# Will this change to a Trainium2 kernel pass its check?

The kernel runs 3 model parts in a row (bitnet, griffin, tinyllama) on the 8 cores of one Trainium2 chip. It is written with Tile and Bass and kept as a source tree under src/, which a build step joins into one file. The check builds it, runs it in the instruction-level simulator with the race detector on, and compares the outputs with a reference. The source before the change passes.

## The change

~~~diff
--- a/src/griffin/gates.py
+++ b/src/griffin/gates.py
@@ -23,32 +23,28 @@
         nc.scalar.activation(t["keep"], t["tr"], AF.Exp, scale=c, bias=c)
         nc.vector.scalar_tensor_tensor(t["minus"], t["keep"], -1.0, t["keep"], op0=OP.mult, op1=OP.mult)
         nc.vector.tensor_scalar(t["left"], t["minus"], 1.0, FLOOR, op0=OP.add, op1=OP.max)
-    def root(self):
-        self.k.nc.scalar.activation(self.t["root"], self.t["left"], AF.Sqrt)
-    def feed(self, psi, u):
+    def gate(self, psi, u):
         nc, t, i = self.k.nc, self.t, self.i
-        nc.vector.scalar_tensor_tensor(t["g1"], t["root"], 0.5, u, op0=OP.mult, op1=OP.mult)
         nc.scalar.activation(t["ti"], psi, AF.Tanh, scale=0.5, bias=self.half[:, 2 + i : 3 + i])
-        nc.vector.scalar_tensor_tensor(t["feed"], t["ti"], 1.0, t["g1"], op0=OP.add, op1=OP.mult)
+        nc.vector.scalar_tensor_tensor(t["g1"], t["ti"], 1.0, u, op0=OP.add, op1=OP.mult)
     def trail(self, out):
-        self.k.nc.vector.tensor_tensor_scan(out, self.t["keep"], self.t["feed"], 0.0, op0=OP.mult, op1=OP.add)
+        nc, t = self.k.nc, self.t
+        nc.scalar.activation(t["root"], t["left"], AF.Sqrt)
+        nc.vector.scalar_tensor_tensor(t["feed"], t["g1"], 0.5, t["root"], op0=OP.mult, op1=OP.mult)
+        nc.vector.tensor_tensor_scan(out, t["keep"], t["feed"], 0.0, op0=OP.mult, op1=OP.add)
 def recurrence(k, ex, gathered, chunks, wr, wi, u, side, prepared):
     (first, rest), mine = chunk_sources(chunks), k.tile("g_z_mine")
-    outputs = [Output(k.arena.bank("ri")[:, 0:T], w, c) for w in (wr, wi) for c in OWN_COLUMNS]
-    gates = [Gates(k, i, prepared) for i in range(2)]
-    for out in outputs[:2]:
+    outputs = [[Output(k.arena.bank("ri")[:, 0:T], w, c) for w in (wr, wi)] for c in OWN_COLUMNS]
+    for out in outputs[0]:
         out.add(k, first, False)
-    for n in range(2):
-        outputs[n].add(k, rest, True)
-        gates[n].keep(outputs[n].view)
-    for gate in gates:
-        gate.root()
-    load_table(k, 1, AF.Gelu_apprx_tanh)
-    for i in range(2):
-        outputs[2 + i].add(k, first + rest, True)
-        gates[i].feed(outputs[2 + i].view, u[i])
-        trail = k.tile(f"g_trail{i}")
-        gates[i].trail(trail[:])
+    for i, (keep, gate) in enumerate(outputs):
+        gates, trail = Gates(k, i, prepared), k.tile(f"g_trail{i}")
+        keep.add(k, first + rest if i else rest, True)
+        gates.keep(keep.view)
+        gate.add(k, first + rest if i else rest, True)
+        gates.gate(gate.view, u[i])
+        gates.trail(trail[:])
+        load_table(k, 1 + i, AF.Gelu_apprx_tanh if i else AF.Exp)
         k.nc.vector.tensor_tensor(mine[:, i, :], trail[:], side[i][:], op=OP.mult)
         ex.gather(gathered[i][:], mine[:, i, :])
 
--- a/src/griffin/layer.py
+++ b/src/griffin/layer.py
@@ -10,8 +10,7 @@
     w, x = k.stream, [y0[:, i, :] for i in range(2)]
     u, z = ([k.tile(f"g_{n}{i}") for i in range(2)] for n in "uz")
     keep_warm(k, 2.5)
-    for tiles, engine in ((range(10), "dve"), (range(10, 16), "act")):
-        branches.gain_weights(k, w["g_wu"], tiles, engine)
+    branches.gain_weights(k, w["g_wu"], range(8, 16), "dve")
     branches.gain_weights(k, w["g_wy"], range(8), "act")
     with exchange(k, u) as ex:
         rstd = Rstd(k, "g_n1", handover.rows, D)
--- a/src/griffin/plan.py
+++ b/src/griffin/plan.py
@@ -14,7 +14,7 @@
     *weight_plan("g_wd", 32, OWN, 2, 5, 10),
     ("g_rate", [P, 2], F32, 3, 7),
     ("g_half_b", [P, 4], F32, 3, 7),
-    *[(f"g_table{i}", [P, 1], F32, 6, 9) for i in range(2)],
+    *[(f"g_table{i}", [P, 1], F32, 6, 9) for i in range(3)],
     *[(f"g_sq{i}", [P, T], BF, 5, 6) for i in TWO],
     *[(f"g_x{i}", [P, 8, 1, T], BF, 5, 8) for i in TWO],
     ("g_row", [1, T], F32, 5, 6),
--- a/src/windows.py
+++ b/src/windows.py
@@ -1,13 +1,13 @@
 START, AFTER_MIX, IN_UP, IN_DOWN, IN_BRANCHES, IN_GATES, IN_OUT, IN_UP2, IN_PROJECT = range(9)
 WINDOWS = [
     ["b_wk", "b_wv", "b_wq", "b_wo"],
-    ["b_wg:4"],
-    ["b_wg:1", "b_wu", "b_wd"],
-    ["g_wu", "g_wy:1"],
-    ["g_wy:1", "g_wr"],
-    ["g_wi", "g_wo", "g_wg:2"],
-    ["g_wg:2"],
-    ["g_wup", "g_wd"],
+    ["b_wg"],
+    ["b_wu", "g_wu:1", "b_wd"],
+    ["g_wu:1", "g_wy:1"],
+    ["g_wy:1", "g_wr", "g_wi:1"],
+    ["g_wi:1", "g_wg:3", "g_wo"],
+    ["g_wg:1", "g_wup:1"],
+    ["g_wup:3", "g_wd"],
     ["t_wk", "t_wv", "t_wq", "t_kp_raw", "t_vp_raw", "t_wo", "b_ws"],
 ]
 LANDED = range(IN_UP, len(WINDOWS))
~~~

## Review

The diff narrows the gain_weights ranges for g_wu in src/griffin/layer.py, moves weight windows in src/windows.py, and adds a third g_table in src/griffin/plan.py. Which lines of src/ define or call gain_weights, load_table, weight_plan, WINDOWS, LANDED and the g_wu, g_table and chunk_sources names?

~~~text
$ grep -rnE 'gain_weights|load_table|weight_plan|WINDOWS|LANDED|g_wu\b|g_table|chunk_sources|landed|OWN_COLUMNS' src
src/griffin/gates.py:3:from src.griffin.config import OWN_COLUMNS, T, chunk_sources
src/griffin/gates.py:13:def load_table(k, n, func):
src/griffin/gates.py:14:    out = k.tile(f"g_table{n}")
src/griffin/gates.py:36:    (first, rest), mine = chunk_sources(chunks), k.tile("g_z_mine")
src/griffin/gates.py:37:    outputs = [Output(k.arena.bank("ri")[:, 0:T], w, c) for w in (wr, wi) for c in OWN_COLUMNS]
src/griffin/gates.py:46:    load_table(k, 1, AF.Gelu_apprx_tanh)
src/griffin/config.py:7:OWN_COLUMNS = [slice(i, OWN, 2) for i in range(2)]
src/griffin/config.py:9:def chunk_sources(chunks):
src/griffin/layer.py:14:        branches.gain_weights(k, w["g_wu"], tiles, engine)
src/griffin/layer.py:15:    branches.gain_weights(k, w["g_wy"], range(8), "act")
src/griffin/layer.py:18:        own_u, side = branches.branches(k, ex, u, handover.chunks, rstd, w["g_wu"], w["g_wy"], conv)
src/griffin/layer.py:20:    gates.load_table(k, 0, AF.Exp)
src/griffin/plan.py:3:from src.common.stream import weight_plan
src/griffin/plan.py:7:    *weight_plan("g_wu", 16, OWN, 2, 2, 6),
src/griffin/plan.py:8:    *weight_plan("g_wy", 16, OWN, 2, 2, 6),
src/griffin/plan.py:9:    *weight_plan("g_wr", 16, OWN, 2, 3, 7),
src/griffin/plan.py:10:    *weight_plan("g_wi", 16, OWN, 2, 3, 7),
src/griffin/plan.py:11:    *weight_plan("g_wo", 16, OWN, 2, 3, 8),
src/griffin/plan.py:12:    *weight_plan("g_wg", 16, OWN_HIDDEN, 4, 4, 9),
src/griffin/plan.py:13:    *weight_plan("g_wup", 16, OWN_HIDDEN, 4, 5, 9),
src/griffin/plan.py:14:    *weight_plan("g_wd", 32, OWN, 2, 5, 10),
src/griffin/plan.py:17:    *[(f"g_table{i}", [P, 1], F32, 6, 9) for i in range(2)],
src/griffin/weights.py:3:    ("g_wu", grouped("griffin_w_u", 2, 2)),
src/griffin/ffn.py:4:from src.griffin.config import HIDDEN_COLUMNS, OWN_COLUMNS, T, chunk_sources
src/griffin/ffn.py:14:    outputs = [Output(k.arena.bank("go")[:, 0:T], weights, OWN_COLUMNS[i]) for i in range(2)]
src/griffin/ffn.py:15:    waves(k, outputs, chunk_sources(chunks), 1, done)
src/griffin/ffn.py:28:    first, rest = chunk_sources(chunks)
src/griffin/ffn.py:55:    outputs = [Output(k.arena.bank("gd")[:, 0:T], weights, OWN_COLUMNS[i]) for i in range(2)]
src/griffin/ffn.py:56:    waves(k, outputs, chunk_sources(chunks), 3, finish)
src/griffin/branches.py:3:from src.griffin.config import OWN_COLUMNS, T, chunk_sources
src/griffin/branches.py:14:def gain_weights(k, weights, tiles, engine):
src/griffin/branches.py:33:    nc, (first, rest) = k.nc, chunk_sources(chunks)
src/griffin/branches.py:34:    outputs = [Output(k.arena.bank("uy")[:, 0:T], w, OWN_COLUMNS[i]) for w in (wu, wy) for i in range(2)]
src/griffin/branches.py:47:    gain_weights(k, wy, range(8, 16), "act")
src/windows.py:2:WINDOWS = [
src/windows.py:6:    ["g_wu", "g_wy:1"],
src/windows.py:13:LANDED = range(IN_UP, len(WINDOWS))
src/schedule.py:10:from src.common.stream import Stream, landed_plan
src/schedule.py:22:from src.windows import LANDED, WINDOWS
src/schedule.py:23:PLAN = [*consts.PLAN, *warm.PLAN, *landed_plan(LANDED), *vectors.plan(VECTOR_ROWS), *BITNET, *GRIFFIN, *TINYLLAMA]
(53 lines in all)
~~~

The grep placed gain_weights at src/griffin/branches.py:14, a call for g_wy at line 47 of that file, and the g_wu call at src/griffin/layer.py:14; with the diff, g_wu tiles 0 to 7 lose that call. Does branches.py scale those tiles elsewhere, and which tiles do the products read?

~~~text
$ cat -n src/griffin/branches.py | sed -n '1,75p'
1	from src.common.base import AF, OP, P
2	from src.common.linear import Output
3	from src.griffin.config import OWN_COLUMNS, T, chunk_sources
4	def prepare(k):
5	    v, bias, total = k.nc.vector, k.vectors.both("griffin_b_u"), k.tile("g_bias")
6	    wide = [k.tile(f"g_wide{i}") for i in range(2)]
7	    v.tensor_tensor(total[:], k.vectors.both("griffin_taps0"), k.vectors.both("griffin_taps1"), op=OP.add)
8	    for j in (2, 3):
9	        v.tensor_tensor(total[:], total[:], k.vectors.both(f"griffin_taps{j}"), op=OP.add)
10	    v.tensor_tensor(total[:], total[:], bias, op=OP.mult)
11	    for i in range(2):
12	        v.tensor_scalar(wide[i][:, 0:3], k.vectors("griffin_b_u", i).to_broadcast([P, 3]), -1.0, None, op0=OP.mult)
13	    return total, wide
14	def gain_weights(k, weights, tiles, engine):
15	    for tile in tiles:
16	        view, gain = weights(tile), k.vectors(f"griffin_g_a{tile // 2}", tile % 2)
17	        if engine == "act":
18	            k.nc.scalar.activation(view, view, AF.Copy, scale=gain)
19	        else:
20	            k.nc.vector.tensor_scalar(view, view, gain, None, op0=OP.mult)
21	def convolve(k, i, wide, total, mine):
22	    v, acc = k.nc.vector, [k.tile(f"g_conv{i}_{j}") for j in range(4)]
23	    tap = lambda j: k.vectors(f"griffin_taps{j}", i)
24	    v.tensor_scalar(acc[0][:], wide[:, 0:T], tap(0), total[:, i : i + 1], op0=OP.mult, op1=OP.add)
25	    for j in (1, 2):
26	        v.scalar_tensor_tensor(acc[j][:], wide[:, j : j + T], tap(j), acc[j - 1][:], op0=OP.mult, op1=OP.add)
27	    def last(out):
28	        v.scalar_tensor_tensor(out, wide[:, 3 : 3 + T], tap(3), acc[2][:], op0=OP.mult, op1=OP.add)
29	        return out
30	    last(mine)
31	    return lambda: last(acc[3][:])
32	def branches(k, ex, gathered, chunks, rstd, wu, wy, prepared):
33	    nc, (first, rest) = k.nc, chunk_sources(chunks)
34	    outputs = [Output(k.arena.bank("uy")[:, 0:T], w, OWN_COLUMNS[i]) for w in (wu, wy) for i in range(2)]
35	    total, wide = prepared
36	    for out in outputs[:2]:
37	        out.add(k, first, False)
38	    outputs[0].add(k, rest, True)
39	    rstd.totals()
40	    outputs[1].add(k, rest, True)
41	    r, own, side, mine = rstd.spread(), [], [], k.tile("g_u_mine")
42	    for i in range(2):
43	        nc.vector.tensor_tensor(wide[i][:, 3 : 3 + T], outputs[i].view, r[:], op=OP.mult)
44	        own.append(convolve(k, i, wide[i], total, mine[:, i, :]))
45	        ex.gather(gathered[i][:], mine[:, i, :])
46	    own = [make() for make in own]
47	    gain_weights(k, wy, range(8, 16), "act")
48	    for i in range(2):
49	        outputs[2 + i].add(k, first + rest, True)
50	        a = k.tile(f"g_side_in{i}")
51	        nc.vector.tensor_tensor(a[:], outputs[2 + i].view, r[:], op=OP.mult)
52	        side.append(k.tile(f"g_side{i}"))
53	        nc.scalar.activation(side[i][:], a[:], AF.Gelu_apprx_tanh, bias=k.vectors("griffin_b_y", i))
54	    return own, side
~~~

The grep also showed WINDOWS at src/windows.py:2 and Stream with landed_plan imported in src/schedule.py:10 from src/common/stream.py. How does the stream turn a window entry with a colon count into transfers, waits and tile slots for weight_plan parts?

~~~text
$ cat -n src/common/stream.py | sed -n '1,80p'
1	from src.common.base import BF, P
2	from src.common.exchange import reads_gathered
3	RING = 24
4	def weight_plan(name, tiles, columns, parts, born, dies):
5	    return [(f"{name}_{i}", [P, n, columns], BF, born, dies) for i, (_, n) in enumerate(cut(tiles, parts))]
6	def landed_plan(windows):
7	    return [(f"landed{n}", [1, 8], BF, 0, 99) for n in windows]
8	def cut(tiles, parts):
9	    step = -(-tiles // parts)
10	    return [(first, min(step, tiles - first)) for first in range(0, tiles, step)]
11	class Weight:
12	    def __init__(self, tiles, step):
13	        self.tiles, self.step = tiles, step
14	    def __call__(self, tile, columns=slice(None)):
15	        return self.tiles[tile // self.step][:, tile % self.step, columns]
16	class Stream:
17	    def __init__(self, k, loads, windows):
18	        self.k, self.done, self.count = k, {}, 0
19	        self.sems = [k.tc.alloc_semaphore(f"stream{i}") for i in range(RING)]
20	        self.loads, self.windows = dict(loads), windows
21	        assert set(self.loads) == {n.partition(":")[0] for w in windows for n in w}
22	    def issue(self, tile, pairs, reads=(), queue=None):
23	        k, sem = self.k, self.sems[self.count % RING]
24	        self.count += 1
25	        with k.tc.tile_critical(name=f"load{self.count}", done={(sem, 16 * len(pairs)): [t[:] for t in (tile, *reads)]}):
26	            for out, in_ in pairs:
27	                (queue or k.nc.sync).dma_start(out=out, in_=in_).then_inc(sem, 16)
28	    def load(self, item):
29	        name, _, count = item.partition(":")
30	        makers = self.loads[name](self.k)
31	        weight = self.done.setdefault(name, Weight([], 0))
32	        first = len(weight.tiles)
33	        for i in range(first, first + int(count) if count else len(makers)):
34	            tile = self.k.tile(f"{name}_{i}")
35	            self.issue(tile, makers[i](tile))
36	            weight.tiles.append(tile)
37	            weight.step = weight.tiles[0].shape[1]
38	    def window(self, n, after=None, sent=None):
39	        if sent is not None:
40	            tile = self.k.arena.made[sent]
41	            at = (slice(0, 1), *[0] * (len(tile.shape) - 2), slice(0, 8))
42	            source = self.k.zeros if tile.dtype == BF else self.k.consts.ones32
43	            self.k.nc.sync.dma_start(out=tile[at], in_=source[0:1, 0:8])
44	        if after is not None:
45	            tile = self.k.tile(f"landed{n}")
46	            reads_gathered(self.k, self.k.nc.sync.dma_start(out=tile[:], in_=after[0:1, 0:8]))
47	        for item in self.windows[n]:
48	            self.load(item)
49	    def __getitem__(self, name: str):
50	        return self.done[name]
51	def by_rows(pieces, parts, pattern="(k p) c -> p k c", **sizes):
52	    views = [(at, v.rearrange(pattern, **(sizes or dict(p=P))), v.shape[1]) for at, v in pieces]
53	    def part(first, n):
54	        return lambda tile: [(tile[:, :, at : at + width], v[:, first : first + n, :]) for at, v, width in views]
55	    return [part(first, n) for first, n in cut(views[0][1].shape[1], parts)]
56	def sliced(weight, parts):
57	    return lambda k: by_rows([(0, k.ins[weight][:, :])], parts)
58	def grouped(weight, group, parts, run=None):
59	    def load_short(k):
60	        view = k.ins[weight].rearrange("(r p i) c -> i p r c", p=P, i=group)
61	        def part(first, n):
62	            at = [(i, slice(c, c + run)) for i in range(group) for c in range(0, view.shape[3], run)]
63	            return lambda tile: [(tile[:, i::group, c], view[i, :, first : first + n, c]) for i, c in at]
64	        return [part(first, n) for first, n in cut(view.shape[2], parts)]
65	    def load(k):
66	        view = k.ins[weight].rearrange("(r p i) c -> p r (i c)", p=P, i=group)
67	        ranks = view.shape[1]
68	        def part(first, n):
69	            return lambda tile: [(tile[:].rearrange("p (r i) c -> p r (i c)", i=group), view[:, first : first + n])]
70	        return [part(first, n) for first, n in cut(ranks, parts)]
71	    return load_short if run else load
~~~

src/griffin/branches.py lines 32 to 54 show no scaling of g_wu, and its line 47 scales g_wy tiles 8 to 15; src/common/stream.py lines 33 to 36 take pieces in order by count. The earlier list was cut at 40 of 53 lines, so which lines in all of src/ call gain_weights or name griffin_g_a, stream windows or weight plans?

~~~text
$ grep -rnE 'gain_weights|griffin_g_a|\.window\(|weight_plan\(|IN_UP\b|AFTER_MIX|griffin_w_u' src
src/griffin/layer.py:14:        branches.gain_weights(k, w["g_wu"], tiles, engine)
src/griffin/layer.py:15:    branches.gain_weights(k, w["g_wy"], range(8), "act")
src/griffin/layer.py:19:    w.window(IN_GATES, u[0][:, 0, 0, :])
src/griffin/layer.py:25:    w.window(IN_OUT, z[0][:, 0, 0, :])
src/griffin/layer.py:31:    w.window(IN_UP2, handover.chunks[0][:, 0, 0, :])
src/griffin/layer.py:37:    w.window(IN_PROJECT, hidden[2][:, 0, 0, :])
src/griffin/plan.py:7:    *weight_plan("g_wu", 16, OWN, 2, 2, 6),
src/griffin/plan.py:8:    *weight_plan("g_wy", 16, OWN, 2, 2, 6),
src/griffin/plan.py:9:    *weight_plan("g_wr", 16, OWN, 2, 3, 7),
src/griffin/plan.py:10:    *weight_plan("g_wi", 16, OWN, 2, 3, 7),
src/griffin/plan.py:11:    *weight_plan("g_wo", 16, OWN, 2, 3, 8),
src/griffin/plan.py:12:    *weight_plan("g_wg", 16, OWN_HIDDEN, 4, 4, 9),
src/griffin/plan.py:13:    *weight_plan("g_wup", 16, OWN_HIDDEN, 4, 5, 9),
src/griffin/plan.py:14:    *weight_plan("g_wd", 32, OWN, 2, 5, 10),
src/griffin/weights.py:3:    ("g_wu", grouped("griffin_w_u", 2, 2)),
src/griffin/branches.py:14:def gain_weights(k, weights, tiles, engine):
src/griffin/branches.py:16:        view, gain = weights(tile), k.vectors(f"griffin_g_a{tile // 2}", tile % 2)
src/griffin/branches.py:47:    gain_weights(k, wy, range(8, 16), "act")
src/windows.py:1:START, AFTER_MIX, IN_UP, IN_DOWN, IN_BRANCHES, IN_GATES, IN_OUT, IN_UP2, IN_PROJECT = range(9)
src/windows.py:13:LANDED = range(IN_UP, len(WINDOWS))
src/inputs.py:19:    sources.append(([f"griffin_g_a{r}" for r in range(8)], ins["griffin_g_a"].rearrange("(r c) -> r c", r=8)))
src/common/stream.py:4:def weight_plan(name, tiles, columns, parts, born, dies):
src/tinyllama/plan.py:5:    *weight_plan("t_wq", 16, 512, 2, 9, 11),
src/tinyllama/plan.py:6:    *weight_plan("t_wk", 16, 64, 1, 9, 11),
src/tinyllama/plan.py:7:    *weight_plan("t_wv", 16, 64, 1, 9, 11),
src/tinyllama/plan.py:8:    *weight_plan("t_wo", 16, OWN, 1, 10, 13),
src/bitnet/layer.py:12:from src.windows import AFTER_MIX, IN_BRANCHES, IN_DOWN, IN_UP, START
src/bitnet/layer.py:17:    k.stream.window(START)
src/bitnet/layer.py:78:    w.window(IN_DOWN, hidden[1][:, 0, :])
src/bitnet/layer.py:89:    w.window(IN_BRANCHES, handover.chunks[0][:, 0, 0, :])
src/bitnet/layer.py:97:    k.stream.window(AFTER_MIX, sent="b_mix_mine1")
src/bitnet/layer.py:103:    k.stream.window(IN_UP, handover.chunks[0][:, 0, :])
src/bitnet/plan.py:35:    *weight_plan("b_wq", TILES, OWN, 4, 0, 2),
src/bitnet/plan.py:36:    *weight_plan("b_wo", TILES, OWN, 4, 0, 3),
~~~

The grep placed the g_wu call at src/griffin/layer.py:14, before the branches call on line 18 of that file. What stands around those lines, where do windows stand in order, and does anything else scale the input or weights by the norm gain?

~~~text
$ cat -n src/griffin/layer.py | sed -n '1,50p'
1	from src.common.base import AF
2	from src.common.exchange import exchange
3	from src.common.handover import HandOver
4	from src.common.norms import Rstd
5	from src.common.warm import keep_warm
6	from src.griffin import branches, ffn, gates
7	from src.griffin.config import D
8	from src.windows import IN_GATES, IN_OUT, IN_PROJECT, IN_UP2
9	def run(k, y0, handover, rates, conv, last_output, send_next):
10	    w, x = k.stream, [y0[:, i, :] for i in range(2)]
11	    u, z = ([k.tile(f"g_{n}{i}") for i in range(2)] for n in "uz")
12	    keep_warm(k, 2.5)
13	    for tiles, engine in ((range(10), "dve"), (range(10, 16), "act")):
14	        branches.gain_weights(k, w["g_wu"], tiles, engine)
15	    branches.gain_weights(k, w["g_wy"], range(8), "act")
16	    with exchange(k, u) as ex:
17	        rstd = Rstd(k, "g_n1", handover.rows, D)
18	        own_u, side = branches.branches(k, ex, u, handover.chunks, rstd, w["g_wu"], w["g_wy"], conv)
19	    w.window(IN_GATES, u[0][:, 0, 0, :])
20	    gates.load_table(k, 0, AF.Exp)
21	    with exchange(k, [*z, last_output.tails]) as ex:
22	        last_output.send(ex)
23	        last_output.turn(0)
24	        gates.recurrence(k, ex, z, u, w["g_wr"], w["g_wi"], own_u, side, rates)
25	    w.window(IN_OUT, z[0][:, 0, 0, :])
26	    last_output.turn(1)
27	    keep_warm(k, 2.0)
28	    handover = HandOver(k, ("g_sq1_", "g_x1g", "g_row1", "g_rows1"), 2)
29	    with exchange(k, handover.outs) as ex:
30	        x1 = ffn.output_projection(k, ex, handover, z, w["g_wo"], x)
31	    w.window(IN_UP2, handover.chunks[0][:, 0, 0, :])
32	    hidden = [k.tile(f"g_hid{i}") for i in range(4)]
33	    keep_warm(k, 3.0)
34	    with exchange(k, hidden) as ex:
35	        started = ffn.start_up(k, handover.chunks, Rstd(k, "g_n2", handover.rows, D), w["g_wg"], w["g_wup"])
36	        ffn.finish_up(k, ex, hidden, handover.chunks, started, w["g_wup"])
37	    w.window(IN_PROJECT, hidden[2][:, 0, 0, :])
38	    gathered = k.tile("t_x")
39	    keep_warm(k, 3.0)
40	    with exchange(k, [gathered]) as ex:
41	        y = ffn.down(k, hidden, w["g_wd"], x1)
42	        send_next(ex, gathered, y)
43	    return y, gathered
~~~

The diff reorders recurrence in src/griffin/gates.py, pairing the r and i Outputs of each column half and moving the Sqrt into trail. What tiles does Gates hold and which lines ahead of the hunk write keep, minus, left and the g_table tiles?

~~~text
$ cat -n src/griffin/gates.py | sed -n '1,56p'
1	from src.common.base import AF, OP
2	from src.common.linear import Output
3	from src.griffin.config import OWN_COLUMNS, T, chunk_sources
4	FLOOR = 2.0**-100
5	def prepare(k):
6	    nc = k.nc
7	    rate, half = k.tile("g_rate"), k.tile("g_half_b")
8	    nc.scalar.activation(rate[:], k.vectors.both("griffin_rate"), AF.Softplus)
9	    nc.vector.tensor_scalar(rate[:], rate[:], -4.0, None, op0=OP.mult)
10	    for n, name in enumerate(("griffin_b_r", "griffin_b_i")):
11	        nc.vector.tensor_scalar(half[:, 2 * n : 2 * n + 2], k.vectors.both(name), 0.5, None, op0=OP.mult)
12	    return rate, half
13	def load_table(k, n, func):
14	    out = k.tile(f"g_table{n}")
15	    k.nc.scalar.activation(out[:], k.consts.ones32[:, 0:1], func)
16	class Gates:
17	    def __init__(self, k, i, prepared):
18	        self.k, self.i, (self.rate, self.half) = k, i, prepared
19	        self.t = {n: k.tile(f"g_{n}{i}")[:] for n in ("tr", "ti", "keep", "minus", "left", "root", "g1", "feed")}
20	    def keep(self, psr):
21	        nc, t, c, i = self.k.nc, self.t, self.rate[:, self.i : self.i + 1], self.i
22	        nc.scalar.activation(t["tr"], psr, AF.Tanh, scale=0.5, bias=self.half[:, i : i + 1])
23	        nc.scalar.activation(t["keep"], t["tr"], AF.Exp, scale=c, bias=c)
24	        nc.vector.scalar_tensor_tensor(t["minus"], t["keep"], -1.0, t["keep"], op0=OP.mult, op1=OP.mult)
25	        nc.vector.tensor_scalar(t["left"], t["minus"], 1.0, FLOOR, op0=OP.add, op1=OP.max)
26	    def root(self):
27	        self.k.nc.scalar.activation(self.t["root"], self.t["left"], AF.Sqrt)
28	    def feed(self, psi, u):
29	        nc, t, i = self.k.nc, self.t, self.i
30	        nc.vector.scalar_tensor_tensor(t["g1"], t["root"], 0.5, u, op0=OP.mult, op1=OP.mult)
31	        nc.scalar.activation(t["ti"], psi, AF.Tanh, scale=0.5, bias=self.half[:, 2 + i : 3 + i])
32	        nc.vector.scalar_tensor_tensor(t["feed"], t["ti"], 1.0, t["g1"], op0=OP.add, op1=OP.mult)
33	    def trail(self, out):
34	        self.k.nc.vector.tensor_tensor_scan(out, self.t["keep"], self.t["feed"], 0.0, op0=OP.mult, op1=OP.add)
35	def recurrence(k, ex, gathered, chunks, wr, wi, u, side, prepared):
36	    (first, rest), mine = chunk_sources(chunks), k.tile("g_z_mine")
37	    outputs = [Output(k.arena.bank("ri")[:, 0:T], w, c) for w in (wr, wi) for c in OWN_COLUMNS]
38	    gates = [Gates(k, i, prepared) for i in range(2)]
39	    for out in outputs[:2]:
40	        out.add(k, first, False)
41	    for n in range(2):
42	        outputs[n].add(k, rest, True)
43	        gates[n].keep(outputs[n].view)
44	    for gate in gates:
45	        gate.root()
46	    load_table(k, 1, AF.Gelu_apprx_tanh)
47	    for i in range(2):
48	        outputs[2 + i].add(k, first + rest, True)
49	        gates[i].feed(outputs[2 + i].view, u[i])
50	        trail = k.tile(f"g_trail{i}")
51	        gates[i].trail(trail[:])
52	        k.nc.vector.tensor_tensor(mine[:, i, :], trail[:], side[i][:], op=OP.mult)
53	        ex.gather(gathered[i][:], mine[:, i, :])
~~~

src/griffin/layer.py line 14 holds the g_wu scaling of all 16 tiles, and the listings show the other scaling calls, layer.py line 15 and branches.py line 47, on g_wy; gates.py line 37 takes four ri banks up front. Which file defines bank, made and tile of the arena, and which plan lines name ri and uy?

~~~text
$ grep -rnE 'def bank|def tile\b|made\b|"ri"|"uy"|"go"|class Arena|banks' src
src/griffin/gates.py:37:    outputs = [Output(k.arena.bank("ri")[:, 0:T], w, c) for w in (wr, wi) for c in OWN_COLUMNS]
src/griffin/ffn.py:14:    outputs = [Output(k.arena.bank("go")[:, 0:T], weights, OWN_COLUMNS[i]) for i in range(2)]
src/griffin/ffn.py:29:    banks = [k.arena.bank("gu") for _ in range(6)]
src/griffin/ffn.py:30:    gates = [Output(banks[i // 2][:, i % 2 * T : (i % 2 + 1) * T], wg, HIDDEN_COLUMNS[i], i % 2 == 0) for i in range(4)]
src/griffin/ffn.py:31:    lifts = [Output(banks[2 + i][:, 0:T], wup, HIDDEN_COLUMNS[i]) for i in range(4)]
src/griffin/ffn.py:43:        scratch, used = [k.tile(f"g_h_{n}{i}") for n in "abc"], [banks[2 + i], *(banks[:2] if i == 3 else [])]
src/griffin/branches.py:34:    outputs = [Output(k.arena.bank("uy")[:, 0:T], w, OWN_COLUMNS[i]) for w in (wu, wy) for i in range(2)]
src/schedule.py:1:from src.banks import BANKS
src/schedule.py:26:    made = {}
src/schedule.py:29:        made["angles"] = angles.load(k)
src/schedule.py:31:        made["rates"], made["conv"] = gates.prepare(k), branches.prepare(k)
src/schedule.py:32:        made["angles"] = angles.spread(k, made["angles"])
src/schedule.py:37:    y1, x3 = griffin.run(k, y0, handover, made["rates"], made["conv"], output0, send_x3)
src/schedule.py:48:    tinyllama.run(k, y1, x3, blocks, made["angles"], [all1, all_shared], other_outputs, last_stores)
src/banks.py:20:    "uy": (5, 6, 7, 0),
src/banks.py:21:    "ri": (1, 2, 3, 4),
src/banks.py:22:    "go": (5, 6),
src/common/arena.py:25:class Arena:
src/common/arena.py:26:    def __init__(self, sbuf, psum, entries: list[tuple], banks: dict[str, tuple]):
src/common/arena.py:27:        self.sbuf, self.psum, self.banks, self.uses, self.made = sbuf, psum, banks, {}, {}
src/common/arena.py:31:    def tile(self, name: str):
src/common/arena.py:33:        self.made[name] = tile = self.sbuf.tile(e.shape, e.dtype, name=name, tag=name, offset=e.offset)
src/common/arena.py:35:    def bank(self, name: str, dtype=F32):
src/common/arena.py:37:        bank = self.banks[name][n % len(self.banks[name])]
src/common/gated.py:3:    def __init__(self, gate, output, sources, scratch, result, whole, banks, lift=None):
src/common/gated.py:5:        self.result, self.whole, self.banks = result, whole, banks
src/common/gated.py:16:            for tile in (*job.scratch, *job.banks):
src/common/stream.py:40:            tile = self.k.arena.made[sent]
src/common/kernel.py:25:    def tile(self, name):
src/tinyllama/attend.py:29:def softmax(k, tile, banks):
src/tinyllama/attend.py:31:    n = banks[0].shape[0]
src/tinyllama/attend.py:33:    for i, bank in enumerate(banks):
src/tinyllama/attend.py:36:    for i, (bank, k0) in enumerate(zip(banks, (0, 512))):
src/tinyllama/attend.py:75:    banks = [scores(k, t, blocks, kT) for t in range(2)]
src/tinyllama/attend.py:76:    rows = [softmax(k, t, banks[t]) for t in range(2)]
src/bitnet/ffn.py:40:    banks = [k.arena.bank("gu") for _ in range(6)]
src/bitnet/ffn.py:41:    gates, lifts = ([Output(banks[at + i][:, 0:T], w, slice(i, 3 * P, 3)) for i in range(3)] for at, w in ((0, wg), (3, wu)))
src/bitnet/ffn.py:52:        Job(gates[i].view, lifts[i], every if i else None, scratch[i], mine[i][:], mine[i], [banks[i], banks[3 + i]])
src/bitnet/embed.py:28:    banks = [k.arena.half("turn")[:, 0 : 3 * T].rearrange("p (j t) -> p j t", j=3) for _ in range(7)]
src/bitnet/embed.py:30:        for b, bank in enumerate(banks):
(45 lines in all)
~~~

The grep showed windows issued in src/bitnet/layer.py at lines 78, 89, 97 and 103; with the diff, line 97 loads b_wg, line 103 b_wu and the first g_wu piece, and line 78 the second g_wu piece. Which work of bitnet stands before and after the windows at lines 78 and 89, so that an earlier load could wait on a reader issued later?

~~~text
$ cat -n src/bitnet/layer.py | sed -n '14,93p'
14	    x, gain = embed.load_input(k)
15	    after_input()
16	    k.rank = Rank(k.nc.sync)
17	    k.stream.window(START)
18	    k.rank_dve = Rank(k.nc.vector)
19	    k.consts = Consts(k)
20	    mask = attend.make_mask(k)
21	    prepare(k)
22	    table = angles.load_angles(k)
23	    k.last_head = load_last_head(k)
24	    angles.double(k, table)
25	    return x, gain, table, mask
26	def turned_input(k, x, gain):
27	    k.sums = k.tile("b_ss")
28	    embed.squares(k, x, 0, "act")
29	    embed.squares(k, x, 1, "dve")
30	    hT = embed.turn_input(k, x, gain)
31	    embed.squares(k, x, 2, "act")
32	    return hT, embed.norm(k)
33	def pair_keys_values(k, hT, rstd, table):
34	    w, vT = k.stream, k.tile("b_vT")
35	    rope = qkv.Rope(k, 0, "b_kT0", qkv.project_all(k, "kv", hT, w["b_wk"]))
36	    k.nc.scalar.copy(vT[:], qkv.project_all(k, "kv", hT, w["b_wv"]))
37	    k.scaled_sign = k.tile("b_scaled_sign")
38	    k.nc.vector.tensor_scalar(k.scaled_sign[:], k.consts.sign[:], SCALE**0.5, None, op0=OP.mult)
39	    tables = angles.turn_angles(k, table, embed.spread_norm(k, rstd))
40	    return tables, rope.finish(tables), qkv.turn_values(k, 0, vT, rstd)
41	def attention(k, hT, rstd, table, mask):
42	    w, last, chunks = k.stream, [k.tile(f"b_{n}4T") for n in "kv"], [k.tile(f"b_mix{i}") for i in range(3)]
43	    with exchange(k, [*last, *chunks], 4) as ex:
44	        tables, keys, values = pair_keys_values(k, hT, rstd, table)
45	        half_tables, k.mask, half = angles.half_tables(k, tables), attend.half_mask(k, mask), k.tile("b_hT_half")
46	        embed.take_half(k, half[:], hT)
47	        rope0 = qkv.query(k, 0, hT, w["b_wq"])
48	        share = qkv.project_all(k, "kv", hT, k.last_head, slice(0, 2 * qkv.KV_SHARE))
49	        query0 = rope0.finish(tables, k.nc.vector)
50	        qkv.send_last_head(k, ex, share, last)
51	        rows0 = attend.Rows(k, 0, attend.scores(k, 0, query0, keys))
52	        rope1 = qkv.query(k, 1, hT, w["b_wq"])
53	        rows0 = rows0.normalized()
54	        query1 = rope1.finish(tables)
55	        turned0 = attend.turn(k, 0, rows0)
56	        rope2 = qkv.query(k, 2, half, w["b_wq"])
57	        ex.gather(chunks[0][:], attend.mix(k, 0, turned0, values)[:])
58	        rows1 = attend.Rows(k, 1, attend.scores(k, 1, query1, keys))
59	        query2 = rope2.finish(half_tables)
60	        last_keys = qkv.Rope(k, 1, "b_kT1", last[0], in_psum=False).finish(tables)
61	        turned1 = attend.turn(k, 1, rows1.normalized())
62	        ex.gather(chunks[1][:], attend.mix(k, 1, turned1, values)[:])
63	        rows2 = attend.Rows(k, 2, attend.scores(k, 2, query2, last_keys))
64	        last_values = qkv.turn_values(k, 1, last[1], rstd)
65	        turned2 = attend.turn(k, 2, rows2.normalized())
66	        ex.gather(chunks[2][:].rearrange("p a (b t) -> p (a b) t", b=2), attend.mix(k, 2, turned2, last_values)[:])
67	    return chunks
68	def feed_forward(k, x1, handover, meanwhile):
69	    w = k.stream
70	    rest = ffn.rest_weights(k, w["b_wg"], w["b_wu"])
71	    meanwhile()
72	    hidden = [k.tile(f"b_hid{i}") for i in range(4)]
73	    ffn.clear_rests(k, hidden)
74	    keep_warm(k, 2.5)
75	    with exchange(k, hidden) as ex:
76	        rstd = Rstd(k, "b_n2", handover.rows, D, power=1)
77	        ffn.up(k, ex, hidden, handover.chunks, rstd, w["b_wg"], w["b_wu"], rest)
78	    w.window(IN_DOWN, hidden[1][:, 0, :])
79	    handover, shared = HandOver(k, ("g_sq", "g_x", "g_row", "g_rows"), 2), Shared(k, hidden, x1[2])
80	    for n in range(3):
81	        shared.take(n)
82	    with exchange(k, handover.outs) as ex:
83	        def done(i, y):
84	            ex.gather(handover.chunks[i][:], y[:, i, :])
85	            handover.square(i, y[:, i, :])
86	        y, tail = ffn.down(k, hidden, w["b_wd"], x1, done)
87	        handover.send_squares(ex)
88	    shared.take(3)
89	    w.window(IN_BRANCHES, handover.chunks[0][:, 0, 0, :])
90	    return y, tail, handover, shared
91	def run(k, after_input, meanwhile):
92	    x, gain, table, mask = load(k, after_input)
93	    own = embed.load_own_input(k)
~~~

The grep showed src/bitnet/plan.py with born and dies columns at lines 35 and 36. What intervals do the b_wg, b_wu and b_wd tiles have against the g_wu and g_wi intervals printed from src/griffin/plan.py?

~~~text
$ cat -n src/bitnet/plan.py | sed -n '1,60p'
1	from src.bitnet.config import HALF, KV_SHARE, OWN, OWN_HIDDEN, REST_ROWS, T, TILES
2	from src.common.base import BF, F32, P
3	from src.common.norms import rstd_plan
4	from src.common.stream import weight_plan
5	THREE = range(3)
6	WIDTH = (T, T, HALF)
7	ROWS = [
8	    *[(f"b_wg_{i}", [P, 4, OWN_HIDDEN], BF, 0, 4) for i in range(5)],
9	    *[(f"b_wu_{i}", [P, 4, OWN_HIDDEN], BF, 0, 4) for i in range(5)],
10	    *[(f"b_wr_{i}", [P, 4, REST_ROWS], BF, 3, 4) for i in range(5)],
11	    *[(f"b_wd_{i}", [P, 8, 256], BF, 1, 5) for i in THREE],
12	    ("b_wd_3", [P, 4, 256], BF, 1, 5),
13	    *[(f"b_ws_{i}", [P, 8, P], BF, 10, 13) for i in THREE],
14	    ("b_ws_3", [P, 4, P], BF, 10, 13),
15	]
16	PLAN = [
17	    *[(f"b_x{t}", [P, 2560], BF, 0, 0) for t in THREE],
18	    *[(f"b_junk{t}", [P, 2560], BF, 0, 0) for t in THREE],
19	    ("b_gain_bf", [P, TILES], BF, 0, 0),
20	    ("b_gain", [P, TILES], F32, 0, 0),
21	    ("b_xown", [P, 3, 256], BF, 0, 2),
22	    ("b_xshared", [P, 2, P], BF, 0, 2),
23	    ("b_ss", [P, 3], F32, 0, 0),
24	    ("b_rstd", [P, 3], F32, 0, 2),
25	    ("b_rspread", [P, T], F32, 0, 1),
26	    ("b_rdiag", [P, T], F32, 0, 1),
27	    ("b_angles", [P, 2, 3, P], BF, 0, 1),
28	    ("b_scaled_sign", [P, 1], F32, 0, 1),
29	    ("b_hT", [P, TILES, T], BF, 0, 2),
30	    ("b_hT_half", [P, TILES, HALF], BF, 1, 2),
31	    *[(f"b_{n}_all", [P, T], F32, 1, 2) for n in ("cos", "sin")],
32	    *[(f"b_{n}_half", [P, HALF], F32, 1, 2) for n in ("cos", "sin")],
33	    *[(f"b_w{n}_0", [P, TILES, P], BF, 0, 1) for n in "kv"],
34	    ("b_w4", [P, TILES, 2 * KV_SHARE], BF, 0, 2),
35	    *weight_plan("b_wq", TILES, OWN, 4, 0, 2),
36	    *weight_plan("b_wo", TILES, OWN, 4, 0, 3),
37	    *ROWS,
38	    *[(f"b_xT{i}", [P, WIDTH[i]], BF, 2, 3) for i in THREE],
39	    ("b_vT", [P, T], BF, 1, 1),
40	    ("b_kv4_mine", [2 * KV_SHARE, T], BF, 1, 3),
41	    *[(f"b_{n}4T", [P, T], BF, 1, 2) for n in "kv"],
42	    *[(f"b_v{i}", [P, 3, P], BF, 1, 2) for i in range(2)],
43	    ("b_mask", [P, 608], BF, 0, 2),
44	    ("b_mask_half", [P, 2, T], BF, 0, 2),
45	    *[(f"b_kT{i}", [P, T], BF, 1, 2) for i in range(2)],
46	    *[(f"b_qT{i}", [P, WIDTH[i]], BF, 1, 2) for i in THREE],
47	    *[(f"b_rope_{n}{i}", [P, T], F32, 1, 1 if i == 0 else 2) for n in ("sw", "a", "b") for i in range(5)],
48	    *[(f"b_p{i}_{t}", [P, T], BF, 2, 2) for i in THREE for t in THREE],
49	    *[(f"b_pT{i}", [P, 3, WIDTH[i]], BF, 2, 2) for i in THREE],
50	    *[(f"b_stat{i}", [P, 3, 3], F32, 2, 2) for i in THREE],
51	    *[(f"b_mix_mine{i}", [P, WIDTH[i]], BF, 2, 3) for i in THREE],
52	    *[(f"b_mix{i}", [P, 8, T], BF, 1, 3) for i in range(2)],
53	    ("b_mix2", [P, 4, T], BF, 1, 3),
54	    *[(f"b_mixh{i}", [P, 8, HALF], BF, 3, 3) for i in range(2)],
55	    ("b_mixh2", [P, 4, HALF], BF, 3, 3),
56	    *[(f"b_x1_{i}", [P, WIDTH[i]], F32, 3, (5, 5, 13)[i]) for i in THREE],
57	    *[(f"b_x1_mine{i}", [P, WIDTH[i]], BF, 3, 4) for i in THREE],
58	    *[(f"b_sq{i}", [P, WIDTH[i]], BF, 3, 3) for i in THREE],
59	    *[(f"b_x1g{i}", [P, 8, T], BF, 3, 4) for i in range(2)],
60	    ("b_x1g2", [P, 4, T], BF, 3, 4),
~~~

src/bitnet/layer.py line 84 gathers y into handover.chunks with no gain, and src/griffin/layer.py line 14 puts the gain on g_wu; src/bitnet/plan.py lines 8 and 9 give b_wg and b_wu birth 0 and death 4. Do the inputs in reference.py give griffin_g_a values other than one, and how does the norm use them?

~~~text
$ cat -n reference.py | sed -n '1,80p'
1	"""3 layers in a row; each one after the first takes a block of the output before it, and every output is returned.
2	1. One Llama-style squared-ReLU 2B (BitNet b1.58 shapes, bf16 weights) layer on a 320-token prompt.
3	2. RecurrentGemma-style recurrent block on 256 positions.
4	3. One TinyLlama-1.1B layer, one new token for each of 48 sequences with a cache of 640: the attention half.
5	"""
6	import jax
7	import jax.numpy as jnp
8	kernel_name = 'stack_bitnet_griffin_tinyllama'
9	
10	def _draw(key, shape, scale, shift):
11	    return (shift + scale * jax.random.normal(key, shape, jnp.float32)).astype(jnp.bfloat16)
12	
13	def _angles(first, count, width, base):
14	    steps = base ** (-jnp.arange(0, width, 2, dtype=jnp.float32) / width)
15	    return jnp.arange(first, first + count, dtype=jnp.float32)[:, None] * steps[None, :]
16	
17	def setup_inputs():
18	    ks = jax.random.split(jax.random.key(0), 39)
19	    return {'bitnet_x': _draw(ks[0], (320, 2560), 1.0, 0.0), 'bitnet_g_a': _draw(ks[1], (2560,), 0.1, 1.0), 'bitnet_w_q': _draw(ks[2], (2560, 2560), 0.025694, 0.0), 'bitnet_w_k': _draw(ks[3], (2560, 640), 0.025694, 0.0), 'bitnet_w_v': _draw(ks[4], (2560, 640), 0.019764, 0.0), 'bitnet_w_o': _draw(ks[5], (2560, 2560), 0.039528, 0.0), 'bitnet_g_m': _draw(ks[6], (2560,), 0.1, 1.0), 'bitnet_w_gate': _draw(ks[7], (2560, 3456), 0.019764, 0.0), 'bitnet_w_up': _draw(ks[8], (2560, 3456), 0.019764, 0.0), 'bitnet_w_down': _draw(ks[9], (3456, 2560), 0.01701, 0.0), 'bitnet_cos': jnp.cos(_angles(0, 320, 128, 500000.0)).astype(jnp.bfloat16), 'bitnet_sin': jnp.sin(_angles(0, 320, 128, 500000.0)).astype(jnp.bfloat16), 'griffin_g_a': _draw(ks[12], (2048,), 0.1, 1.0), 'griffin_w_y': _draw(ks[13], (2048, 2048), 0.022097, 0.0), 'griffin_b_y': _draw(ks[14], (2048,), 0.1, 0.0), 'griffin_w_u': _draw(ks[15], (
20	
21	def _rms(v, gain, eps):
22	    return v * jax.lax.rsqrt(jnp.mean(v * v, axis=-1, keepdims=True) + eps) * gain
23	
24	def _turn_bitnet(v, cos, sin):
25	    n = cos.shape[-1]
26	    lo, hi, rest = (v[..., :n].copy(), v[..., n:2 * n].copy(), v[..., 2 * n:].copy())
27	    return jnp.concatenate([lo * cos - hi * sin, hi * cos + lo * sin, rest], axis=-1)
28	
29	def _turn_tinyllama(v, cos, sin):
30	    n = cos.shape[-1]
31	    lo, hi, rest = (v[..., :n].copy(), v[..., n:2 * n].copy(), v[..., 2 * n:].copy())
32	    return jnp.concatenate([lo * cos - hi * sin, hi * cos + lo * sin, rest], axis=-1)
33	
34	def _bitnet(x, g_a, w_q, w_k, w_v, w_o, g_m, w_gate, w_up, w_down, cos, sin):
35	    x, g_a, w_q, w_k, w_v, w_o, g_m, w_gate, w_up, w_down, cos, sin = (a.astype(jnp.float32) for a in (x, g_a, w_q, w_k, w_v, w_o, g_m, w_gate, w_up, w_down, cos, sin))
36	    h = _rms(x, g_a, 1e-06)
37	    q = (h @ w_q).reshape(320, 5, 4, 128)
38	    k = (h @ w_k).reshape(320, 5, 128)
39	    val = (h @ w_v).reshape(320, 5, 128)
40	    q = _turn_bitnet(q, cos[:, None, None, :], sin[:, None, None, :])
41	    k = _turn_bitnet(k, cos[:, None, :], sin[:, None, :])
42	    s = jnp.einsum('tkge,rke->kgtr', q, k) * 0.088388348
43	    gap = jnp.arange(320)[:, None] - jnp.arange(320)[None, :]
44	    s = jnp.where(gap >= 0, s, -jnp.inf)
45	    mix = jnp.einsum('kgtr,rke->tkge', jax.nn.softmax(s, axis=-1), val).reshape(320, 2560)
46	    y = mix @ w_o
47	    x = x + y
48	    h = _rms(x, g_m, 1e-06)
49	    hid = jnp.square(jnp.maximum(h @ w_gate, 0.0)) * (h @ w_up)
50	    y = hid @ w_down
51	    x = x + y
52	    return x.astype(jnp.bfloat16)
53	
54	def _griffin(x, g_a, w_y, b_y, w_u, b_u, taps, rate, w_r, b_r, w_i, b_i, w_o, b_o, g_m, w_mgate, w_mup, w_mdown):
55	    x, g_a, w_y, b_y, w_u, b_u, taps, rate, w_r, b_r, w_i, b_i, w_o, b_o, g_m, w_mgate, w_mup, w_mdown = (a.astype(jnp.float32) for a in (x, g_a, w_y, b_y, w_u, b_u, taps, rate, w_r, b_r, w_i, b_i, w_o, b_o, g_m, w_mgate, w_mup, w_mdown))
56	    h = _rms(x, g_a, 1e-06)
57	    side = jax.nn.gelu(h @ w_y + b_y, approximate=True)
58	    u = h @ w_u + b_u
59	    wide = jnp.pad(u, ((3, 0), (0, 0)))
60	    u = sum((wide[j:j + 256, :] * taps[j] for j in range(4)))
61	    keep = jnp.exp(-8.0 * jax.nn.sigmoid(u @ w_r + b_r) * jax.nn.softplus(rate))
62	    feed = jnp.sqrt(1.0 - keep * keep) * jax.nn.sigmoid(u @ w_i + b_i) * u
63	
64	    def step(state, now):
65	        state = now[0] * state + now[1]
66	        return (state, state)
67	    _, trail = jax.lax.scan(step, jnp.zeros_like(u[0]), (keep, feed))
68	    x = x + trail * side @ w_o + b_o
69	    h = _rms(x, g_m, 1e-06)
70	    hid = jax.nn.gelu(h @ w_mgate, approximate=True) * (h @ w_mup)
71	    y = hid @ w_mdown
72	    x = x + y
73	    return x.astype(jnp.bfloat16)
74	
75	def _tinyllama(x, g_a, w_q, w_k, w_v, k_past, v_past, w_o, cos, sin):
76	    x, g_a, w_q, w_k, w_v, k_past, v_past, w_o, cos, sin = (a.astype(jnp.float32) for a in (x, g_a, w_q, w_k, w_v, k_past, v_past, w_o, cos, sin))
77	    h = _rms(x, g_a, 1e-06)
78	    q = (h @ w_q).reshape(48, 4, 8, 64)
79	    k = (h @ w_k).reshape(48, 4, 64)
80	    val = (h @ w_v).reshape(48, 4, 64)
~~~

The grep gave class Arena at src/common/arena.py:25, and src/banks.py:21 gives ri banks 1 to 4, so four ri Outputs take four different banks. How does the arena place tiles by the born and dies columns, and can a tile loaded in an earlier window share bytes with a live one?

~~~text
$ cat -n src/common/arena.py | sed -n '1,60p'
1	from src.common.base import BF, F32, P, size_of
2	LIMIT = 207 * 1024
3	BANK_BYTES = 2048
4	class Entry:
5	    def __init__(self, name, shape, dtype, born, dies):
6	        self.name, self.shape, self.dtype, self.born, self.dies = name, list(shape), dtype, born, dies
7	        size = size_of(dtype)
8	        for n in shape[1:]:
9	            size *= n
10	        self.size = -(-size // 32) * 32
11	        self.offset = None
12	def place(entries: list[Entry], limit: int = LIMIT) -> int:
13	    top, done = 0, []
14	    for e in sorted(entries, key=lambda e: (-e.size, e.born, e.name)):
15	        spot = 0
16	        for other in sorted((o for o in done if o.born <= e.dies and e.born <= o.dies), key=lambda o: o.offset):
17	            if other.offset - spot >= e.size:
18	                break
19	            spot = max(spot, other.offset + other.size)
20	        e.offset = spot
21	        done.append(e)
22	        top = max(top, spot + e.size)
23	    assert top <= limit, f"SBUF plan needs {top} bytes a partition, {limit} are there"
24	    return top
25	class Arena:
26	    def __init__(self, sbuf, psum, entries: list[tuple], banks: dict[str, tuple]):
27	        self.sbuf, self.psum, self.banks, self.uses, self.made = sbuf, psum, banks, {}, {}
28	        self.entries = {e[0]: Entry(*e) for e in entries}
29	        assert len(self.entries) == len(entries), "two entries of one name"
30	        self.top = place(list(self.entries.values()))
31	    def tile(self, name: str):
32	        e = self.entries.pop(name)
33	        self.made[name] = tile = self.sbuf.tile(e.shape, e.dtype, name=name, tag=name, offset=e.offset)
34	        return tile
35	    def bank(self, name: str, dtype=F32):
36	        n = self.uses[name] = self.uses.get(name, -1) + 1
37	        bank = self.banks[name][n % len(self.banks[name])]
38	        shape = [P, BANK_BYTES // size_of(dtype)]
39	        return self.psum.tile(shape, dtype, name=f"{name}_{n}", tag=f"{name}_{bank}", offset=bank * BANK_BYTES)
40	    def half(self, name: str):
41	        return self.bank(name, BF)
42	def usage(entries) -> list[int]:
43	    return [sum(e.size for e in entries if e.born <= s <= e.dies) for s in range(14)]
~~~

The check has not run yet, so the size of the permitted error stays unread, as does the fit of the third g_table under the SBUF limit. The gain missing on half of g_wu weighs most. Does the changed kernel fail the comparison with the reference, as the lines on g_wu indicate?

## Verdict

1. The change loads the first piece of g_wu and pieces of other weights in earlier windows, pairs the r and i products per half in recurrence, and drops the g_wu gain for tiles 0 to 7. 2. Before, layer.py lines 13-14 scaled g_wu tiles 0-9 on the vector engine and 10-15 on the scalar engine. Afterwards range(8, 16) alone remains. The grep for gain_weights shows the other calls at layer.py:15 and branches.py:47, both for g_wy. branches.py:36-40 multiplies the g_wu weights with chunks, which bitnet/layer.py:84 gathers from y without a gain; r at line 43 is the norm's spread factor. 3. reference.py:19 draws griffin_g_a around 1.0 with scale 0.1, and lines 56-58 apply it before w_u, so half of the input rows of w_u enter u without it. 4. Banks: banks.py:21 gives ri four banks for four Outputs, so no sharing among them. 5. Gate algebra: feed is still (ti+1) times u times 0.5 times root, in a new order. 6. Moved loads: arena.py:16 shares bytes only between disjoint intervals; g_wu is born 2, g_wi 3, g_wg 4 and g_wup 5, and the earlier windows likely follow the former owners' last reads. 7. Open: ring semaphore reuse after 24 loads, the gate tiles' intervals, the SBUF fit of g_table2 and the tolerance were not read through. They weigh less than the missing gain, which likely gives an output outside tolerance.

Forecast: wrong values.

## The check

~~~text
tile_stack_bitnet_griffin_tinyllama.py: 51 modules, 1854 lines
Relative error of output 0 in the simulator: 5.014e-03
Relative error of output 1 in the simulator: 3.155e-02
Relative error of output 2 in the simulator: 3.254e-02
E   AssertionError: relative error 3.155239e-02 > 2e-2 in output 1
E   assert 0.03155238789250208 < 0.02
1 failed
~~~

## Finding the cause

The run put the relative error of output 1 at 3.155e-02 against a limit of 2e-2, as the missing g_wu gain on tiles 0 to 7 would likely do. The diff loads that half in IN_UP, before feed_forward calls meanwhile. What do src/schedule.py lines 24 to 50 do with meanwhile, and is the g_wu half scaled there?

~~~text
$ cat -n src/schedule.py | sed -n '20,60p'
20	from src.tinyllama import weights as tinyllama_weights
21	from src.tinyllama.plan import PLAN as TINYLLAMA
22	from src.windows import LANDED, WINDOWS
23	PLAN = [*consts.PLAN, *warm.PLAN, *landed_plan(LANDED), *vectors.plan(VECTOR_ROWS), *BITNET, *GRIFFIN, *TINYLLAMA]
24	LOADS = [*bitnet_weights.LOADS, *griffin_weights.LOADS, *tinyllama_weights.LOADS]
25	def layers(k):
26	    made = {}
27	    def after_input():
28	        k.vectors = load_vectors(k)
29	        made["angles"] = angles.load(k)
30	    def before_up():
31	        made["rates"], made["conv"] = gates.prepare(k), branches.prepare(k)
32	        made["angles"] = angles.spread(k, made["angles"])
33	    y0, tail, handover, shared = bitnet.run(k, after_input, before_up)
34	    output0, all1, all_shared = out0.Output(k, tail, handover.chunks), k.tile("g_y_all"), k.tile("b_y_shared")
35	    blocks = cache.query_blocks(k)
36	    send_x3 = lambda ex, gathered, y: qkv.send(k, ex, gathered, y)
37	    y1, x3 = griffin.run(k, y0, handover, made["rates"], made["conv"], output0, send_x3)
38	    turned = out1.turn_output(k, y1)
39	    def other_outputs(ex):
40	        out1.send(k, ex, all1, turned)
41	        shared.project(k.stream["b_ws"])
42	        k.nc.gpsimd.tensor_copy(all_shared[:, 0], shared.mine[:])
43	        ex.to_first(all_shared[:], [(lambda r: all_shared[:, r], shared.mine[:])])
44	        store_on_first(k, [*output0.stores(), *out1.stores(k, all1)])
45	        keep_warm(k, 5.0)
46	    def last_stores():
47	        store_on_first(k, shared.stores(all_shared), "act")
48	    tinyllama.run(k, y1, x3, blocks, made["angles"], [all1, all_shared], other_outputs, last_stores)
49	def run(tc, ins, outs):
50	    with tc.sbuf_pool(name="sbuf", bufs=1) as sbuf, tc.psum_pool(name="psum", bufs=1) as psum:
51	        k = Kernel(tc, ins, outs, Arena(sbuf, psum, PLAN, BANKS))
52	        with tc.manual_schedule():
53	            k.stream = Stream(k, LOADS, WINDOWS)
54	            layers(k)
~~~

src/schedule.py lines 33, 37 and 48 run the layers, and src/bitnet/layer.py calls five of the windows. What stands in src/bitnet/layer.py between the AFTER_MIX and IN_UP windows and ahead of feed_forward, as the place where an early scaling could sit?

~~~text
$ cat -n src/bitnet/layer.py | sed -n '68,115p'
68	def feed_forward(k, x1, handover, meanwhile):
69	    w = k.stream
70	    rest = ffn.rest_weights(k, w["b_wg"], w["b_wu"])
71	    meanwhile()
72	    hidden = [k.tile(f"b_hid{i}") for i in range(4)]
73	    ffn.clear_rests(k, hidden)
74	    keep_warm(k, 2.5)
75	    with exchange(k, hidden) as ex:
76	        rstd = Rstd(k, "b_n2", handover.rows, D, power=1)
77	        ffn.up(k, ex, hidden, handover.chunks, rstd, w["b_wg"], w["b_wu"], rest)
78	    w.window(IN_DOWN, hidden[1][:, 0, :])
79	    handover, shared = HandOver(k, ("g_sq", "g_x", "g_row", "g_rows"), 2), Shared(k, hidden, x1[2])
80	    for n in range(3):
81	        shared.take(n)
82	    with exchange(k, handover.outs) as ex:
83	        def done(i, y):
84	            ex.gather(handover.chunks[i][:], y[:, i, :])
85	            handover.square(i, y[:, i, :])
86	        y, tail = ffn.down(k, hidden, w["b_wd"], x1, done)
87	        handover.send_squares(ex)
88	    shared.take(3)
89	    w.window(IN_BRANCHES, handover.chunks[0][:, 0, 0, :])
90	    return y, tail, handover, shared
91	def run(k, after_input, meanwhile):
92	    x, gain, table, mask = load(k, after_input)
93	    own = embed.load_own_input(k)
94	    k.vectors.load_cut(k)
95	    hT, rstd = turned_input(k, x, gain)
96	    chunks = attention(k, hT, rstd, table, mask)
97	    k.stream.window(AFTER_MIX, sent="b_mix_mine1")
98	    xT = embed.turn_own_input(k, *own)
99	    k.vectors.turn(k)
100	    handover = HandOver(k, ("b_sq", "b_x1g", "b_row", "b_rows"), 3)
101	    with exchange(k, handover.outs) as ex:
102	        x1 = wo.output_projection(k, ex, handover, chunks, k.stream["b_wo"], xT)
103	    k.stream.window(IN_UP, handover.chunks[0][:, 0, :])
104	    return feed_forward(k, x1, handover, meanwhile)
~~~

The run's message names output 1 alone in its assertion, and gates.py was reordered by the same change. Does check.log hold any other warning, race, conflict or uninitialized message beside the relative error, which would point to a second fault?

~~~text
$ grep -rnE '[Rr]ace|conflict|uninit|[Ww]arn|deadlock|Relative|Error|SBUF' check.log
28:E   AssertionError: relative error 3.155239e-02 > 2e-2 in output 1
~~~

check.log shows no race, conflict or uninitialized message beside the relative errors, and schedule.py lines 30 to 32 scale no g_wu half in before_up. This patch scales tiles 0 to 7 on the scalar engine in src/griffin/layer.py ahead of branches. Does the error of output 1 fall below 2e-2?

The message names output 1, with relative error 3.155e-02 above 2e-2. The change replaced the loop over range(10) and range(10, 16) in src/griffin/layer.py with one call of gain_weights for g_wu on range(8, 16). The other two calls, layer.py's range(8) and line 47 of branches.py, scale g_wy. Tiles 0 to 7 of g_wu, the piece that src/windows.py now loads in IN_UP, are therefore multiplied without griffin_g_a. The chunks they meet carry y without a gain (bitnet/layer.py line 84), while reference.py lines 56 and 58 put the gain before w_u. The gain has spread 0.1 around 1.0, so u is off, and the recurrence carries this into output 1. The early load itself is not at fault.

~~~diff
--- a/src/griffin/layer.py
+++ b/src/griffin/layer.py
@@ -10,6 +10,7 @@
     w, x = k.stream, [y0[:, i, :] for i in range(2)]
     u, z = ([k.tile(f"g_{n}{i}") for i in range(2)] for n in "uz")
     keep_warm(k, 2.5)
+    branches.gain_weights(k, w["g_wu"], range(8), "act")
     branches.gain_weights(k, w["g_wu"], range(8, 16), "dve")
     branches.gain_weights(k, w["g_wy"], range(8), "act")
     with exchange(k, u) as ex:
~~~

The build is likely accepted, and the run likely ends with output 1 well below the limit of 2e-2. Output 2, which takes a block of output 1, likely falls with it, and output 0 likely stays at about 5.0e-03. The check likely passes without a race message.

~~~text
tile_stack_bitnet_griffin_tinyllama.py: 51 modules, 1855 lines
Relative error of output 0 in the simulator: 5.014e-03
Relative error of output 1 in the simulator: 6.483e-03
Relative error of output 2 in the simulator: 6.536e-03
1 passed
~~~

## Why

The change narrowed the g_wu scaling by gain_weights in src/griffin/layer.py from tiles 0 to 15 to tiles 8 to 15; the other two calls scale g_wy. Tiles 0 to 7 of g_wu therefore entered the products without griffin_g_a, which reference.py draws around 1.0 with scale 0.1 and applies before w_u. The run of the change gave output 1 a relative error of 3.155e-02 against a limit of 2e-2. Adding only the call for range(8), with the new windows and gate order kept, gave 6.483e-03 and a pass, which ties the failure to the missing gain. Here the source before the change and the patched version, which scale all sixteen g_wu tiles ahead of the branches call, passed, and the version that scaled eight failed.

Read before the verdict: src/griffin/branches.py:1-75, src/common/stream.py:1-80, src/griffin/layer.py:1-50, src/griffin/gates.py:1-56, src/bitnet/layer.py:14-93, src/bitnet/plan.py:1-60, reference.py:1-80, src/common/arena.py:1-60.
